# Will this change to a Trainium2 kernel pass its check?

The kernel runs 3 model parts in a row (f5, fnetb, gmlpl) on the 8 cores of one Trainium2 chip. It is written with Tile and Bass and kept as a source tree under src/, which a build step joins into one file. The check builds it, runs it in the instruction-level simulator with the race detector on, and compares the outputs with a reference. The source before the change passes.

## The change

~~~diff
--- a/src/common/consts.py
+++ b/src/common/consts.py
@@ -26,7 +26,7 @@
         self.zeros = env.sb("zeros", [128, 512])
         nc.gpsimd.memset(self.zeros[:], 0.0)
         env.bias_rows = env.sb("bias_rows", [65, BIAS_BYTES // 2])
-        full = env.sb("picks", [128, WIDTH], F32)
+        full = self.picks = env.sb("picks", [128, WIDTH], F32)
         env.stream.load(full, [(full[:], nc.inline_tensor(picks(), name="picks")[:, :])], nc.scalar)
         cut = {name: full[:, lo:lo + width] for name, (lo, width) in COLS.items()}
         self.ident_f, self.same_row = cut["ident"], {1: cut["ident"], 2: cut["same2"], 4: cut["same4"]}
--- a/src/common/ffn.py
+++ b/src/common/ffn.py
@@ -41,8 +41,9 @@
         cut = (size // 128 + 1) // 2
         lo, hi = at // 128, (at + size) // 128
         return [self.turn(s, self.hid, blocks, self.hidT, [token]) for blocks in (range(lo, lo + cut), range(lo + cut, hi)) if len(blocks)]
-    def run(self, x, wup, bup, n_up, wdown, bdown, n_down, extra=None, take=None, warm=0):
-        tiles = [self.xT, self.hid, self.hidT, *self.t_ps, *self.up_ps, self.down_ps, x]
+    def run(self, x, wup, bup, n_up, wdown, bdown, n_down, extra=None, take=None, uses=(), warm=0):
+        tiles = [self.xT, self.hid, self.hidT, *self.t_ps, *self.up_ps, self.down_ps, x,
+                 wup, bup, wdown, bdown, "ident", *uses, *(["zeros"] if warm else [])]
         blocks, zeros = self.W // 128, self.env.consts.zeros
         with Section(self.env, self.tag, tiles) as s:
             cut = (blocks + 1) // 2
--- a/src/common/section.py
+++ b/src/common/section.py
@@ -1,7 +1,10 @@
+from src.common.stream import Blocks, Row
 SETS = 3
 class Section:
     def __init__(self, env, name, tiles):
-        self.env, self.nc, self.name, self.tiles = env, env.nc, name, list(tiles)
+        self.env, self.nc, self.name, self.tiles = env, env.nc, name, []
+        for tile in tiles:
+            self.touch(tile)
         if not hasattr(env, "section_sems"):
             env.section_sems = [{e: env.tc.alloc_semaphore(f"sec{i}_{e}") for e in ("pe", "act", "dve")} for i in range(SETS)]
             env.sections = 0
@@ -20,9 +23,16 @@
             if n and not error[0]:
                 self.done.setdefault((self.sems[engine], n), []).extend(t[:] for t in self.tiles)
         return self.guard.__exit__(*error)
-    def touch(self, tile):
-        if all(tile is not t for t in self.tiles):
-            self.tiles.append(tile)
+    def touch(self, used):
+        if isinstance(used, str):
+            used = [getattr(self.env.consts, used)]
+        elif isinstance(used, Row):
+            used = [self.env.bias_rows, self.env.consts.ones]
+        elif isinstance(used, Blocks):
+            used = used.tiles
+        else:
+            used = [used]
+        self.tiles += [tile for tile in used if all(tile is not t for t in self.tiles)]
     def mark(self, engine, instruction):
         instruction.then_inc(self.sems[engine], 1)
         self.marked[engine] += 1
--- a/src/common/split.py
+++ b/src/common/split.py
@@ -55,7 +55,7 @@
 def block(env, tag, every, wup, bup, wdown, width, banks):
     b = Split(env, tag, 6, banks)
     hidT, part = env.sb(f"{tag}_hidT", [128, 3, T]), env.sb(f"{tag}_part", [128, 2, width])
-    with Section(env, tag, [b.xT, hidT, part, every]) as s:
+    with Section(env, tag, [b.xT, hidT, part, every, wup, bup, wdown, "ident"]) as s:
         tokens = b.turn(s, every)
         b.partial(s, part, hidT, wdown, width, b.inner(s, hidT, wup, 6, bup, tokens))
     return part
--- a/src/f5/attention.py
+++ b/src/f5/attention.py
@@ -75,7 +75,8 @@
         self.free["o"] = self.valued = s.mark("act", copy)
     def run(self):
         slots = {1: self.out["late"][:, 0:2], 2: self.out["late"][:, 2:4], 0: self.out["early"][:, 0:2]}
-        tiles = [*self.q, *self.k, self.v, self.neg, self.rec, *self.p, *self.s_ps, *self.e_ps, self.m_ps, self.o_ps]
+        tiles = [*self.q, *self.k, self.v, self.neg, self.rec, *self.p, *self.s_ps, *self.e_ps, self.m_ps, self.o_ps,
+                 self.xT, self.wm, self.row_v, "ident", "ones"]
         with Section(self.env, "attention", tiles) as s:
             self.values(s, 0)
             self.maximum(s, 0, 0)
--- a/src/f5/block.py
+++ b/src/f5/block.py
@@ -46,7 +46,7 @@
     nc.vector.tensor_scalar(h[:], x1[:], mv[:, 0:1], mv[:, 1:2], ALU.subtract, ALU.mult)
     yield
     core = ffn.Ffn(env, name, group.G, W, 2 * W, banks)
-    ps = core.run(h, w["wup"], w["bup"], 8, w["wdown"], w["bdown"], 16, take=modulated(nc, group, *columns), warm=keep_warm // 2)
+    ps = core.run(h, w["wup"], w["bup"], 8, w["wdown"], w["bdown"], 16, take=modulated(nc, group, *columns[:2]), uses=columns[2:], warm=keep_warm // 2)
     yield
     nc.vector.tensor_tensor(tmp[:], ps[:, 0:W], gate_f[:], ALU.mult)
     y = env.sb(f"y_{name}", [n, 1024])
--- a/src/f5/layer.py
+++ b/src/f5/layer.py
@@ -41,7 +41,7 @@
     col, row_v = qkv.constants(env, *w["qkv"], m0)
     qkv.run(env, xT, wm, col, *tables, heads)
     both = modulation.halves(env, rows)
-    return Attention(env, *heads, xT, wm, row_v), both, (scale, cols[:, 24:32])
+    return Attention(env, *heads, xT, wm, row_v), both, (scale, cols[:, 24:32], scale, cols)
 def run(env, ex):
     w = env.w
     heads = qkv.open_heads(env)
--- a/src/gmlpl/layer.py
+++ b/src/gmlpl/layer.py
@@ -18,7 +18,7 @@
     got = ex.gather("side_got", row[:], "R s t -> S (R s) t")
     yield
     gateT = env.sb("gateT", [128, 3, 256])
-    with Section(env, "gate", [b.xT, gateT]) as s:
+    with Section(env, "gate", [b.xT, gateT, wgate, bgate]) as s:
         b.free = [None] * 4
         b.inner(s, gateT, wgate, 8, bgate, [])
     yield
--- a/src/gmlpl/leave.py
+++ b/src/gmlpl/leave.py
@@ -4,7 +4,7 @@
 from src.gmlpl.enter import residual
 def send(env, ex, zT, wout):
     b, part = split.Split(env, "gm2", 0, (0, 1, 2, 6)), env.sb("gm_part", [128, 2, C.D])
-    with Section(env, "leave", [zT, part]) as s:
+    with Section(env, "leave", [zT, part, wout]) as s:
         b.partial(s, part, zT, wout, C.D, [])
     return ex.scatter("part_got", part[:])
 def finish(env, ex, got, bout, y1):
--- a/src/gmlpl/spatial.py
+++ b/src/gmlpl/spatial.py
@@ -7,7 +7,7 @@
     nc, k = env.nc, env.consts
     side, st = env.sb("side", [128, 2, C.MINE]), env.fp("side_st", [128, 2, 6])
     row = env.fp("side_row", [12, 128])
-    with Section(env, "side", [b.xT, every, side, st]) as s:
+    with Section(env, "side", [b.xT, every, side, st, wside, bside, "ident", "picks"]) as s:
         tokens, taken = b.turn(s, every), []
         for q in range(2):
             ps, i = b.bank(s)
~~~

## Review

The diff widens the tile lists given to Section and lets touch accept names, Row and Blocks. The first question is how src/common/section.py uses its tiles list on entry and on exit.

~~~text
$ cat -n src/common/section.py | sed -n '1,80p'
1	SETS = 3
2	class Section:
3	    def __init__(self, env, name, tiles):
4	        self.env, self.nc, self.name, self.tiles = env, env.nc, name, list(tiles)
5	        if not hasattr(env, "section_sems"):
6	            env.section_sems = [{e: env.tc.alloc_semaphore(f"sec{i}_{e}") for e in ("pe", "act", "dve")} for i in range(SETS)]
7	            env.sections = 0
8	        self.sems = env.section_sems[env.sections % SETS]
9	        env.sections += 1
10	        self.engines = {"pe": env.nc.tensor, "act": env.nc.scalar, "dve": env.nc.vector}
11	        self.marked = dict.fromkeys(self.sems, 0)
12	        self.seen = {e: dict.fromkeys(self.sems, 0) for e in self.sems}
13	        self.done = {}
14	    def __enter__(self):
15	        self.guard = self.env.tc.tile_critical(name=self.name, done=self.done)
16	        self.guard.__enter__()
17	        return self
18	    def __exit__(self, *error):
19	        for engine, n in self.marked.items():
20	            if n and not error[0]:
21	                self.done.setdefault((self.sems[engine], n), []).extend(t[:] for t in self.tiles)
22	        return self.guard.__exit__(*error)
23	    def touch(self, tile):
24	        if all(tile is not t for t in self.tiles):
25	            self.tiles.append(tile)
26	    def mark(self, engine, instruction):
27	        instruction.then_inc(self.sems[engine], 1)
28	        self.marked[engine] += 1
29	        return engine, self.marked[engine]
30	    def need(self, engine, *tokens):
31	        latest = {}
32	        for token in tokens:
33	            if token is not None:
34	                latest[token[0]] = max(latest.get(token[0], 0), token[1])
35	        for source, value in latest.items():
36	            if self.seen[engine][source] < value:
37	                self.engines[engine].wait_ge(self.sems[source], value)
38	                self.seen[engine][source] = value
39	    def ready(self, token, *tiles):
40	        self.done.setdefault((self.sems[token[0]], token[1]), []).extend(t[:] for t in tiles)
~~~

section.py lines 18 to 22 give every listed tile, as t[:], to done under each engine's last mark. What do the documentation pages say of tile_critical and its done argument, and on which lines?

~~~text
$ grep -rnE 'tile_critical|done=|critical' docs
(library or docs, not printed)
~~~

section.py shows a touch method that until now takes one tile. The diff makes it import Blocks and Row from src/common/stream.py. What are Blocks and Row, do they have the tiles attribute used, and does stream.py import section.py back?

~~~text
$ cat -n src/common/stream.py | sed -n '1,80p'
1	from concourse import mybir
2	RING = 24
3	RUN = 1024
4	BIAS_ROWS = {
5	    "bup0": (0, 0, 3072), "bout": (0, 3072, 1024), "bup": (32, 0, 2048), "bo": (32, 2048, 1024), "bdown": (32, 3072, 1024),
6	    "bdown0": (64, 0, 768), "b1up": (64, 768, 384), "b1down": (64, 1152, 768), "bside": (64, 1920, 384), "bgate": (64, 2304, 384),
7	}
8	BIAS_BYTES = 8192
9	class Stream:
10	    def __init__(self, env):
11	        self.env = env
12	        self.sems = [env.tc.alloc_semaphore(f"stream{i}") for i in range(RING)]
13	        self.n, self.gate = 0, None
14	    def load(self, tile, pieces, engine=None, run=None):
15	        if engine is self.env.nc.gpsimd:
16	            for dst, src in pieces:
17	                engine.dma_start(dst, src)
18	            return
19	        sem, gate, self.gate = self.sems[self.n % RING], self.gate, None
20	        self.n += 1
21	        with self.env.tc.tile_critical(name=f"load{self.n}", done={(sem, 16 * len(pieces)): [tile[:]]}) as section:
22	            if gate is not None:
23	                info = mybir.DependencyInfo(mybir.DependencyClass.Sync, mybir.DependencyReason.DATA)
24	                self.env.tc.add_manual_dep(section, gate.ins.name, info, reason="the exchange has the DMA engines first")
25	            for dst, src in pieces:
26	                (engine or self.env.nc.sync).dma_start(dst, src, max_dma_last_dim=run).then_inc(sem, 16)
27	    def hold(self, ins):
28	        self.gate = ins
29	    def row(self, name, src):
30	        line, at, width = BIAS_ROWS[name]
31	        view = self.env.bias_rows[line:line + 1, at:at + width]
32	        self.env.nc.sync.dma_start(view, src.rearrange("(a n) -> a n", a=1))
33	        return Row(view, self.env.consts.ones[line:line + 1, :])
34	class Row:
35	    def __init__(self, view, ones):
36	        self.view, self._ones = view, ones
37	    def __call__(self, col, width):
38	        return self.view[:, col:col + width]
39	    def ones(self, n):
40	        return self._ones[:, 0:n]
41	class Blocks:
42	    def __init__(self, name, n_k, width, step, first, last):
43	        self.name, self.n_k, self.width, self.step, self.last = name, n_k, width, step, last
44	        n = n_k // step
45	        self.first = [first] * n if isinstance(first, str) else first
46	        self.tiles = [None] * n
47	    def plan(self):
48	        return [(f"{self.name}.{i}", 2 * self.step * self.width, first, self.last) for i, first in enumerate(self.first)]
49	    def entries(self, key, engine=None):
50	        stages = list(dict.fromkeys(self.first))
51	        return [(stage, self.name, lambda env, stage=stage: self.load(env, env.ins[key], stage, engine)) for stage in stages]
52	    def load(self, env, src, stage=None, engine=None):
53	        for i, first in enumerate(self.first):
54	            if stage in (None, first):
55	                lo, tile = 128 * self.step * i, env.sb(f"{self.name}.{i}", [128, self.step, self.width])
56	                rows = src[lo:lo + 128 * self.step, :].rearrange("(k p) n -> p k n", p=128)
57	                run = None
58	                if self.step == 1 and self.width > RUN:
59	                    tile_view, rows = tile[:, 0, :], rows[:, 0, :]
60	                    run = max(r for r in (512, 768, 1024) if self.width % r == 0)
61	                env.stream.load(tile, [(tile[:] if run is None else tile_view, rows)], engine and getattr(env.nc, engine), run)
62	                self.tiles[i] = tile
63	        return self
64	    def __call__(self, k, col, width):
65	        return self.tiles[k // self.step][:, k % self.step, col:col + width]
66	def packed_row(env, name, key, groups, width):
67	    t = env.sb(name, [128, width])
68	    env.stream.load(t, [(t[:], env.ins[key].rearrange("(g a n) -> g a n", g=groups, a=1).to_broadcast([groups, 128 // groups, width]))])
69	    return t
~~~

stream.py lines 31 to 62 show Row views, the bias_rows tile, and Blocks.tiles as None entries until load fills them; stream.py imports only mybir at line 1, so no import back. The documentation grep pointed to 02-tile.md lines 118 to 160. What do done lists do to listed and unlisted tiles?

~~~text
$ cat -n docs/trainium-docs/programming-models/02-tile.md | sed -n '114,172p'
(library or docs, not printed)
~~~

stream.py lines 31 and 33 show Row views of bias_rows and consts.ones. The diff names ident, ones, zeros and picks as attributes of consts. Does consts.py hold an attribute of each name, and is each a whole tile or a view of one?

~~~text
$ cat -n src/common/consts.py | sed -n '1,60p'
1	import numpy as np
2	from src.common.env import BF, F32
3	from src.common.stream import BIAS_BYTES
4	COLS = {"ident": (0, 128), "same2": (128, 128), "same4": (256, 128), "apart2": (384, 12), "apart4": (396, 24)}
5	WIDTH = 420
6	PLAN = [
7	    ("picks", 4 * WIDTH, "start", "end"), ("ident", 256, "start", "end"), ("ones", 1024, "start", "end"),
8	    ("ones_f", 64, "start", "end"), ("zeros", 1024, "start", "end"), ("minus_half", 32, "start", "end"),
9	    ("fold_f", 256, "f5_norm", "f5_ffn"), ("fold", 128, "f5_norm", "end"), ("bias_rows", BIAS_BYTES, "start", "end"),
10	]
11	def picks():
12	    p = np.arange(128)
13	    m = np.zeros((128, WIDTH), np.float32)
14	    m[:, 0:128] = np.eye(128)
15	    for groups in (2, 4):
16	        n = 128 // groups
17	        lo, _ = COLS[f"same{groups}"]
18	        m[:, lo:lo + 128] = p[:, None] % n == p[None, :] % n
19	        lo, width = COLS[f"apart{groups}"]
20	        m[:, lo:lo + width] = np.repeat(p[:, None] // n == np.arange(groups)[None, :], 6, axis=1)
21	    return m
22	class Consts:
23	    def __init__(self, env, urgent):
24	        nc = env.nc
25	        urgent()
26	        self.zeros = env.sb("zeros", [128, 512])
27	        nc.gpsimd.memset(self.zeros[:], 0.0)
28	        env.bias_rows = env.sb("bias_rows", [65, BIAS_BYTES // 2])
29	        full = env.sb("picks", [128, WIDTH], F32)
30	        env.stream.load(full, [(full[:], nc.inline_tensor(picks(), name="picks")[:, :])], nc.scalar)
31	        cut = {name: full[:, lo:lo + width] for name, (lo, width) in COLS.items()}
32	        self.ident_f, self.same_row = cut["ident"], {1: cut["ident"], 2: cut["same2"], 4: cut["same4"]}
33	        self.apart = {g: cut[f"apart{g}"].rearrange("p (g s) -> p g s", s=6) for g in (2, 4)}
34	        self.ones = env.sb("ones", [128, 512])
35	        nc.vector.memset(self.ones[:], 1.0)
36	        self.ones_f = env.sb("ones_f", [1, 16], F32)
37	        nc.vector.memset(self.ones_f[:], 1.0)
38	        self.minus_half = env.sb("minus_half", [128, 8], F32)
39	        nc.vector.memset(self.minus_half[:], -0.5)
40	        self.ident = env.sb("ident", [128, 128])
41	    def cast(self, env):
42	        env.nc.scalar.copy(self.ident[:], self.ident_f)
43	    def late(self, env):
44	        m = np.zeros((128, 2, 32), np.float32)
45	        for p in range(16):
46	            for q in range(2):
47	                m[p::16, q, 2 * p + q] = 1.0
48	        full = env.sb("fold_f", [128, 64], F32)
49	        env.stream.load(full, [(full[:], env.nc.inline_tensor(m.reshape(128, 64), name="fold_picks")[:, :])])
50	        self.fold = env.sb("fold", [128, 2, 32])
51	        return full
52	    def finish(self, env, full):
53	        env.nc.gpsimd.tensor_copy(self.fold[:].rearrange("p q m -> p (q m)"), full[:])
~~~

consts.py lines 26 to 40 show zeros, picks, ones and ident are whole env.sb results. The documentation says that drains remain when a context-written tensor goes unlisted, among other cases. The open hazards: an access left behind its engine's last mark, and an incomplete list. Which accesses in split.py are marked, and which follow the last mark?

~~~text
$ cat -n src/common/split.py | sed -n '1,70p'
1	from src.common import packed
2	from src.common.env import ACT, BF
3	from src.common.section import Section
4	T = 256
5	class Split:
6	    def __init__(self, env, tag, n_blocks, banks):
7	        self.env, self.nc, self.tag, self.n_blocks, self.banks = env, env.nc, tag, n_blocks, banks
8	        self.xT = env.sb(f"{tag}_xT", [128, n_blocks, 2, 128]) if n_blocks else None
9	        self.ps = [env.ps(f"{tag}_ps{i}", bank) for i, bank in enumerate(banks)]
10	        self.free, self.used = [None] * len(banks), 0
11	    def bank(self, s):
12	        i = self.used % len(self.ps)
13	        self.used += 1
14	        s.touch(self.ps[i])
15	        s.need("pe", self.free[i])
16	        return self.ps[i], i
17	    def turn(self, s, every):
18	        tokens, half = [], self.n_blocks // 2
19	        for part, engine in enumerate(("act", "dve")):
20	            ps, i = self.bank(s)
21	            view = ps[:].bitcast(BF)[:, 0:half * 256].rearrange("p (k q t) -> p k q t", k=half, q=2)
22	            for k in range(half):
23	                for q in range(2):
24	                    lo = 128 * (half * part + k)
25	                    mm = self.nc.tensor.transpose(view[:, k, q, :], every[:, q, lo:lo + 128], self.env.consts.ident[:])
26	            s.need(engine, s.mark("pe", mm))
27	            copy = self.nc.scalar.copy if engine == "act" else self.nc.vector.tensor_copy
28	            self.free[i] = s.mark(engine, copy(self.xT[:, half * part:half * part + half], view))
29	            tokens.append(self.free[i])
30	        return tokens
31	    def inner(self, s, out, w, n_k, bias, tokens):
32	        last = []
33	        for c in range(3):
34	            ps, i = self.bank(s)
35	            self.nc.tensor.matmul(ps[:, 0:T], bias(128 * c, 128), bias.ones(T), start=True, stop=False)
36	            s.need("pe", *tokens)
37	            for k in range(n_k):
38	                mm = self.nc.tensor.matmul(ps[:, 0:T], w(k, 128 * c, 128), self.xT[:, k].rearrange("p q t -> p (q t)"), start=False, stop=k == n_k - 1)
39	            s.need("act", s.mark("pe", mm))
40	            self.free[i] = s.mark("act", self.nc.scalar.activation(out[:, c, :], ps[:, 0:T], ACT.Gelu_apprx_tanh))
41	            last.append(self.free[i])
42	        return last
43	    def partial(self, s, part, zT, w, width, tokens):
44	        half = width // 2
45	        s.need("pe", *tokens)
46	        for q in range(2):
47	            for n in range(2):
48	                ps, i = self.bank(s)
49	                for c in range(3):
50	                    mm = self.nc.tensor.matmul(ps[:, 0:half], zT[:, c, 128 * q:128 * q + 128], w(c, half * n, half), start=c == 0, stop=c == 2)
51	                engine = ("dve", "act")[n]
52	                s.need(engine, s.mark("pe", mm))
53	                copy = self.nc.scalar.copy if n else self.nc.vector.tensor_copy
54	                self.free[i] = s.mark(engine, copy(part[:, q, half * n:half * n + half], ps[:, 0:half]))
55	def block(env, tag, every, wup, bup, wdown, width, banks):
56	    b = Split(env, tag, 6, banks)
57	    hidT, part = env.sb(f"{tag}_hidT", [128, 3, T]), env.sb(f"{tag}_part", [128, 2, width])
58	    with Section(env, tag, [b.xT, hidT, part, every]) as s:
59	        tokens = b.turn(s, every)
60	        b.partial(s, part, hidT, wdown, width, b.inner(s, hidT, wup, 6, bup, tokens))
61	    return part
62	def fold(env, ps, got, width, bias, extra):
63	    w = width // 4
64	    packed.rows_by_weight(env.nc, ps, 4, w, w, lambda q: env.consts.fold[:, q, :], lambda q, col, size: got[:, q, col:col + size], 2, bias, extra)
~~~

The diff gives ffn.run the weights, the biases, ident, the uses list and, when warm, zeros. In src/common/ffn.py, which engine reads each operand and does a mark follow the last instruction of each engine, including the warm ones?

~~~text
$ cat -n src/common/ffn.py | sed -n '1,80p'
1	from src.common import packed
2	from src.common.env import ACT, BF
3	from src.common.section import Section
4	def pick(xT, groups, blocks):
5	    n = 128 // groups
6	    return lambda k: xT[:, k % blocks, n * (k // blocks):n * (k // blocks) + n]
7	class Ffn:
8	    def __init__(self, env, tag, groups, width, hidden, banks):
9	        self.env, self.nc, self.tag, self.G, self.W, self.H = env, env.nc, tag, groups, width, hidden
10	        self.chunks = [(at, min(512, hidden - at)) for at in range(0, hidden, 512)]
11	        self.t_ps = [env.ps(f"{tag}_t{i}", banks[i], (128, 4, 128), BF) for i in range(2)]
12	        self.up_ps = [env.ps(f"{tag}_u{i}", banks[2 + i]) for i in range(len(self.chunks))]
13	        self.down_ps = env.ps(f"{tag}_d", banks[5])
14	        self.xT = env.sb(f"{tag}_xT", [128, width // 128, 128])
15	        self.hid, self.hidT = env.sb(f"{tag}_hid", [128, hidden]), env.sb(f"{tag}_hidT", [128, hidden // 128, 128])
16	        self.free, self.turns = [None, None], 0
17	    def turn(self, s, src, blocks, out, tokens, take=None):
18	        i = self.turns % 2
19	        self.turns += 1
20	        ps, engine = self.t_ps[i], ("dve", "act")[i]
21	        s.need("pe", self.free[i], *tokens)
22	        for j in blocks:
23	            mm = self.nc.tensor.transpose(ps[:, j - blocks.start, :], src[:, 128 * j:128 * j + 128], self.env.consts.ident[:])
24	        s.need(engine, s.mark("pe", mm))
25	        if take is None:
26	            copy = self.nc.scalar.copy if engine == "act" else self.nc.vector.tensor_copy
27	            last = copy(out[:, blocks.start:blocks.stop, :], ps[:, 0:len(blocks), :])
28	        else:
29	            for j in blocks:
30	                last = take(engine, j, out[:, j, :], ps[:, j - blocks.start, :])
31	        self.free[i] = s.mark(engine, last)
32	        return self.free[i]
33	    def up(self, s, c, n_k, wup, bup, tokens):
34	        at, size = self.chunks[c]
35	        s.need("pe", *tokens)
36	        mm = packed.rows_by_weight(self.nc, self.up_ps[c], self.G, size, self.H, pick(self.xT, self.G, self.W // 128), wup, n_k, bup, at=at)
37	        s.need("act", s.mark("pe", mm))
38	        return s.mark("act", self.nc.scalar.activation(self.hid[:, at:at + size], self.up_ps[c][:, 0:size], ACT.Gelu_apprx_tanh))
39	    def turn_hidden(self, s, c, token):
40	        at, size = self.chunks[c]
41	        cut = (size // 128 + 1) // 2
42	        lo, hi = at // 128, (at + size) // 128
43	        return [self.turn(s, self.hid, blocks, self.hidT, [token]) for blocks in (range(lo, lo + cut), range(lo + cut, hi)) if len(blocks)]
44	    def run(self, x, wup, bup, n_up, wdown, bdown, n_down, extra=None, take=None, warm=0):
45	        tiles = [self.xT, self.hid, self.hidT, *self.t_ps, *self.up_ps, self.down_ps, x]
46	        blocks, zeros = self.W // 128, self.env.consts.zeros
47	        with Section(self.env, self.tag, tiles) as s:
48	            cut = (blocks + 1) // 2
49	            ins = [self.turn(s, x, b, self.xT, [], take) for b in (range(0, cut), range(cut, blocks)) if len(b)]
50	            gelus, outs = [], []
51	            for c in range(len(self.chunks)):
52	                gelus.append(self.up(s, c, n_up, wup, bup, ins))
53	                if c >= 1:
54	                    outs += self.turn_hidden(s, c - 1, gelus[c - 1])
55	            for _ in range(warm):
56	                self.nc.tensor.matmul(self.down_ps[:], zeros[:, 0:128], zeros[:], start=True, stop=True)
57	            outs += self.turn_hidden(s, len(self.chunks) - 1, gelus[-1])
58	            s.need("pe", *outs)
59	            lhs = pick(self.hidT, self.G, self.H // 128)
60	            mm = packed.rows_by_weight(self.nc, self.down_ps, self.G, self.W, self.W, lhs, wdown, n_down, bdown, extra)
61	            s.mark("pe", mm)
62	        return self.down_ps
63	def plan(tag, width, hidden, first, last):
64	    return [(f"{tag}_xT", 2 * width, first, last), (f"{tag}_hid", 2 * hidden, first, last), (f"{tag}_hidT", 2 * hidden, first, last)]
~~~

The diff adds xT, wm, row_v, ident and ones to the attention section. In src/f5/attention.py, which tiles does each engine read or write, and does a mark on that engine follow the last one of each?

~~~text
$ cat -n src/f5/attention.py | sed -n '1,80p'
1	from concourse import mybir
2	from src.common.env import ACT, ALU, F32
3	from src.common.section import Section
4	from src.f5 import config as C
5	UNITS = [(h, g) for g in (1, 2, 0) for h in range(2)]
6	def cols(g, q):
7	    return slice(256 * g + q, 256 * g + 256, 2)
8	class Attention:
9	    def __init__(self, env, q, k, v, xT, wm, row_v):
10	        self.env, self.nc, self.q, self.k, self.v, self.xT, self.wm, self.row_v = env, env.nc, q, k, v, xT, wm, row_v
11	        self.neg, self.rec = env.sb("neg_m", [128, 12]), env.sb("rec", [128, 2, 2, 1], F32)
12	        self.p = [env.sb(f"p{h}", [128, 6, C.T]) for h in range(2)]
13	        self.out = {g.name: env.sb(f"mix_{g.name}", [128, g.slots, 128]) for g in (C.LATE, C.EARLY)}
14	        self.s_ps = [env.ps(f"s_ps{i}", 2 * i, (128, 2, 512)) for i in range(2)]
15	        self.e_ps = [env.ps(f"e_ps{i}", 4 + i, (128, 2, 256)) for i in range(2)]
16	        self.m_ps, self.o_ps = env.ps("m_ps", 6, (1, 2, 128)), env.ps("o_ps", 7)
17	        self.free = {}
18	        self.maxed, self.rowed, self.weighed, self.multiplied, self.valued = {}, {}, {}, {}, None
19	        self.exps = 0
20	    def maximum(self, s, unit, j):
21	        (h, g), ps = UNITS[unit], self.s_ps[j]
22	        s.need("pe", self.free.get(f"s{j}"))
23	        for u in range(2):
24	            mm = self.nc.tensor.matmul(ps[:, u, 0:384], self.q[h][:, cols(g, j)], self.k[h][:, 384 * u:384 * u + 384], start=True, stop=True)
25	        s.need("dve", s.mark("pe", mm))
26	        at = 2 * unit + j
27	        red = self.nc.vector.tensor_reduce(self.neg[:, at:at + 1], ps[:, :, 0:384], mybir.AxisListType.XY, ALU.max, negate=True)
28	        self.free[f"s{j}"] = self.maxed[unit, j] = s.mark("dve", red)
29	    def append(self, s, unit):
30	        h, g = UNITS[unit]
31	        s.need("pe", self.maxed[unit, 0], self.maxed[unit, 1], self.free.get("m"))
32	        for j in range(2):
33	            mm = self.nc.tensor.matmul(self.m_ps[:, j, :], self.neg[:, 2 * unit + j:2 * unit + j + 1], self.env.consts.ident[:], start=True, stop=True)
34	        s.need("act", s.mark("pe", mm))
35	        row = self.q[h][64:65, 256 * g:256 * g + 256].rearrange("a (p q) -> a q p", q=2)
36	        self.free["m"] = self.rowed[unit] = s.mark("act", self.nc.scalar.copy(row, self.m_ps[:]))
37	    def weights(self, s, unit, tiles):
38	        h, g = UNITS[unit]
39	        tokens = slice(256 * g, 256 * g + 256)
40	        for i in tiles:
41	            b = self.exps % 2
42	            self.exps += 1
43	            s.need("pe", self.rowed[unit], self.free.get(f"e{b}"))
44	            for j in range(2):
45	                r = slice(128 * (i + j), 128 * (i + j) + 128)
46	                mm = self.nc.tensor.matmul(self.e_ps[b][:, j, :], self.k[h][:, r], self.q[h][:, tokens], start=True, stop=True)
47	            s.need("act", s.mark("pe", mm))
48	            exp = self.nc.scalar.activation(self.p[h][:, i:i + 2, tokens], self.e_ps[b][:], ACT.Exp, scale=0.125)
49	            self.free[f"e{b}"] = self.weighed[unit] = s.mark("act", exp)
50	    def product(self, s, unit):
51	        (h, g), ps = UNITS[unit], self.o_ps[:, 0:260].rearrange("p (q h e) -> p q h e", q=2, h=2)
52	        s.need("pe", self.weighed[unit], self.valued, self.free.get("o"))
53	        for j in range(2):
54	            for i in range(6):
55	                mm = self.nc.tensor.matmul(ps[:, j, h, :], self.p[h][:, i, cols(g, j)], self.v[:, i, h, :], start=i == 0, stop=i == 5)
56	        self.multiplied[unit] = s.mark("pe", mm)
57	    def finish(self, s, unit, out):
58	        ps = self.o_ps[:, 0:260].rearrange("p (q h e) -> p q h e", q=2, h=2)
59	        s.need("dve", self.multiplied[unit])
60	        s.need("dve", s.mark("dve", self.nc.vector.reciprocal(self.rec[:], ps[:, :, :, 64:65])))
61	        rec = self.rec[:].to_broadcast([128, 2, 2, 64])
62	        div = self.nc.vector.tensor_tensor(out.rearrange("p q (h e) -> p q h e", h=2), ps[:, :, :, 0:64], rec, ALU.mult)
63	        self.free["o"] = s.mark("dve", div)
64	        return self.free["o"]
65	    def values(self, s, lo):
66	        ps = self.o_ps[:, 0:256].rearrange("p (i e) -> p i e", i=2)
67	        s.need("pe", self.free.get("o"))
68	        for i in range(2):
69	            r = slice(128 * (lo + i), 128 * (lo + i) + 128)
70	            self.nc.tensor.matmul(ps[:, i, :], self.env.consts.ones[0:1, 0:128], self.row_v[:], start=True, stop=False)
71	            for k in range(8):
72	                mm = self.nc.tensor.matmul(ps[:, i, :], self.xT[:, k, r], self.wm[:, k, 256:384], start=False, stop=k == 7)
73	        s.need("act", s.mark("pe", mm))
74	        copy = self.nc.scalar.copy(self.v[:, lo:lo + 2, :, 0:64], ps.rearrange("p i (h e) -> p i h e", h=2))
75	        self.free["o"] = self.valued = s.mark("act", copy)
76	    def run(self):
77	        slots = {1: self.out["late"][:, 0:2], 2: self.out["late"][:, 2:4], 0: self.out["early"][:, 0:2]}
78	        tiles = [*self.q, *self.k, self.v, self.neg, self.rec, *self.p, *self.s_ps, *self.e_ps, self.m_ps, self.o_ps]
79	        with Section(self.env, "attention", tiles) as s:
80	            self.values(s, 0)
~~~

The print of src/f5/attention.py stopped at line 80, inside the section that opens at line 79. What does the rest of that body do, and what does its last mark on each engine cover?

~~~text
$ cat -n src/f5/attention.py | sed -n '80,130p'
80	            self.values(s, 0)
81	            self.maximum(s, 0, 0)
82	            self.maximum(s, 0, 1)
83	            self.maximum(s, 1, 0)
84	            for unit in range(7):
85	                if unit < 2:
86	                    self.values(s, 2 * unit + 2)
87	                if unit < 6:
88	                    self.append(s, unit)
89	                if unit < 5:
90	                    self.maximum(s, unit + 1, 1)
91	                if unit < 6:
92	                    self.weights(s, unit, (0, 2))
93	                if unit >= 1:
94	                    self.product(s, unit - 1)
95	                if unit < 4:
96	                    self.maximum(s, unit + 2, 0)
97	                if unit < 6:
98	                    self.weights(s, unit, (4,))
99	                if unit >= 1 and UNITS[unit - 1][0] == 1:
100	                    g = UNITS[unit - 1][1]
101	                    token = self.finish(s, unit - 1, slots[g])
102	                    if g != 1:
103	                        s.ready(token, self.out["late" if g else "early"])
104	        return self.out
~~~

The diff adds wside, bside, ident and picks to the side section of src/gmlpl/spatial.py. Which tiles does the side section use, and is each one of them in the new list?

~~~text
$ cat -n src/gmlpl/spatial.py | sed -n '1,60p'
1	from src.common import norms
2	from src.common.section import Section
3	from src.common.warm import warm
4	from src.common.env import ACT, ALU, F32
5	from src.gmlpl import config as C
6	def side_columns(env, b, every, wside, bside):
7	    nc, k = env.nc, env.consts
8	    side, st = env.sb("side", [128, 2, C.MINE]), env.fp("side_st", [128, 2, 6])
9	    row = env.fp("side_row", [12, 128])
10	    with Section(env, "side", [b.xT, every, side, st]) as s:
11	        tokens, taken = b.turn(s, every), []
12	        for q in range(2):
13	            ps, i = b.bank(s)
14	            nc.tensor.matmul(ps[:, 0:C.MINE], bside.ones(128), bside(0, C.MINE), start=True, stop=False)
15	            s.need("pe", *tokens)
16	            for j in range(8):
17	                mm = nc.tensor.matmul(ps[:, 0:C.MINE], b.xT[:, j, q, :], wside(j, 0, C.MINE), start=False, stop=j == 7)
18	            s.need("act", s.mark("pe", mm))
19	            b.free[i] = s.mark("act", nc.scalar.activation(side[:, q, :], ps[:, 0:C.MINE], ACT.Gelu_apprx_tanh))
20	            s.need("dve", b.free[i])
21	            taken.append(s.mark("dve", nc.vector.bn_stats(st[:, q, :], side[:, q, :])))
22	        ps, i = b.bank(s)
23	        s.need("pe", *taken)
24	        mm = nc.tensor.transpose(ps[0:12, 0:128], st[:].rearrange("p q s -> p (q s)"), k.ident_f[:])
25	        s.need("dve", s.mark("pe", mm))
26	        b.free[i] = s.mark("dve", nc.vector.tensor_copy(row[:], ps[0:12, 0:128]))
27	        s.ready(b.free[i], row)
28	    return side, row
29	def run(env, side, got, gateT, wposT, bpos, g_s, b_s):
30	    nc, k = env.nc, env.consts
31	    ps = env.ps("side_back", 6, (128, 8, 2, 6))
32	    nc.tensor.transpose(ps[:].rearrange("p r q s -> p (r q s)"), got[:], k.ident_f[0:96, 0:96])
33	    warm(env, 8, 7)
34	    every = env.sb("side_ev", [128, 2, 8, 6], F32)
35	    nc.vector.tensor_copy(every[:].rearrange("p q r s -> p r q s"), ps[:])
36	    mv = env.sb("side_mv", [128, 2, 2], F32)
37	    for q in range(2):
38	        nc.vector.bn_aggr(mv[:, q, :], every[:, q, :, :].rearrange("p r s -> p (r s)"))
39	    root = env.sb("side_rs", [128, 2], F32)
40	    norms.rstd(env, root[:], mv[:, :, 1], C.EPS)
41	    norm = env.sb("side_n", [128, 2, C.MINE])
42	    tmp = env.sb("side_tmp", [128, 2, C.MINE])
43	    for q in range(2):
44	        nc.vector.scalar_tensor_tensor(tmp[:, q, :], side[:, q, :], mv[:, q, 0:1], g_s[:], ALU.subtract, ALU.mult)
45	    for q in range(2):
46	        nc.vector.scalar_tensor_tensor(norm[:, q, :], tmp[:, q, :], root[:, q:q + 1], b_s[:], ALU.mult, ALU.add)
47	    zT = env.sb("zT", [128, 3, C.T])
48	    for c in range(3):
49	        ps = env.ps(f"mixed_ps{c}", 3 + c)
50	        nc.tensor.matmul(ps[:, 0:C.T], k.ones[0:1, 0:128], bpos[:].rearrange("a q p -> a (q p)"), start=True, stop=False)
51	        for q in range(2):
52	            nc.tensor.matmul(ps[:, 0:C.T], norm[:, q, 128 * c:128 * c + 128], wposT[:, q, :], start=False, stop=q == 1)
53	        nc.vector.tensor_tensor(zT[:, c, :], ps[:, 0:C.T], gateT[:, c, :], ALU.mult)
54	    return zT
~~~

The section bodies of split.py, ffn.py, attention.py, spatial.py all end each engine on a marked instruction in the lines read. The diff passes columns[2:] as uses in src/f5/block.py and four columns from src/f5/layer.py. Which tiles does take read in block.py?

~~~text
$ cat -n src/f5/block.py | sed -n '1,75p'
1	from src.common import ffn, norms, packed
2	from src.common.cores import own_rows
3	from src.common.env import ACT, ALU, BF, F32
4	from src.common.warm import warm
5	from src.f5 import config as C
6	def load_rows(env, group):
7	    x = env.sb(f"x_{group.name}", [128, group.W])
8	    env.stream.load(x, own_rows(x, env.ins["f5_x"], group.first, group.n_sets, env.pid, group.G))
9	    return x
10	def turned_mix(env, group, got, banks):
11	    nc = env.nc
12	    mixT = env.sb(f"mixT_{group.name}", [128, 8, group.rows])
13	    for g in range(group.n_sets):
14	        ps = env.ps(f"got_ps{g}_{group.name}", banks[g], (128, 2, 128), BF)
15	        for q in range(2):
16	            nc.tensor.transpose(ps[:, q, :], got[:, 2 * g + q, :], env.consts.ident[:])
17	        out = mixT[:, :, 32 * g:32 * g + 32].rearrange("e r (p q) -> e q r p", q=2)
18	        (nc.scalar.copy if g else nc.vector.tensor_copy)(out, ps[:].rearrange("e q (r p) -> e q r p", r=8))
19	    return mixT
20	def modulated(nc, group, scale, shift):
21	    n, nb = group.rows, group.W // 128
22	    def take(engine, j, out, turned):
23	        for g in range(group.G):
24	            kt, at = nb * g + j, slice(n * g, n * g + n)
25	            if engine == "act":
26	                last = nc.scalar.activation(out[:, at], turned[:, at], ACT.Identity, bias=shift[:, kt:kt + 1], scale=scale[:, kt:kt + 1])
27	            else:
28	                last = nc.vector.tensor_scalar(out[:, at], turned[:, at], scale[:, kt:kt + 1], shift[:, kt:kt + 1], ALU.mult, ALU.add)
29	        return last
30	    return take
31	def run(env, group, got, x, gates, columns, w, banks, keep_warm):
32	    nc, n, W, name = env.nc, group.rows, group.W, group.name
33	    gate_a, gate_f = gates
34	    nb = W // 128
35	    mixT = turned_mix(env, group, got, banks)
36	    ps = env.ps(f"o_ps_{name}", banks[2])
37	    packed.rows_by_weight(nc, ps, group.G, W, W, lambda k: mixT[:, k, :], w["wo"], 8, w["bo"])
38	    yield
39	    tmp, x1 = env.fp(f"tmp_{name}", [128, W]), env.fp(f"x1_{name}", [128, W])
40	    nc.vector.tensor_tensor(tmp[:], ps[:, 0:W], gate_a[:], ALU.mult)
41	    nc.vector.tensor_tensor(x1[:], tmp[:], x[:], ALU.add)
42	    warm(env, keep_warm)
43	    mv = norms.stats(env, x1[:], group.G, f"ln_{name}", banks[0], keep_warm)
44	    norms.rstd(env, mv[:, 1:2], mv[:, 1:2], C.EPS)
45	    h = env.sb(f"h_{name}", [128, W])
46	    nc.vector.tensor_scalar(h[:], x1[:], mv[:, 0:1], mv[:, 1:2], ALU.subtract, ALU.mult)
47	    yield
48	    core = ffn.Ffn(env, name, group.G, W, 2 * W, banks)
49	    ps = core.run(h, w["wup"], w["bup"], 8, w["wdown"], w["bdown"], 16, take=modulated(nc, group, *columns), warm=keep_warm // 2)
50	    yield
51	    nc.vector.tensor_tensor(tmp[:], ps[:, 0:W], gate_f[:], ALU.mult)
52	    y = env.sb(f"y_{name}", [n, 1024])
53	    for lo, hi in ((0, 512), (512, 768), (768, 1024)):
54	        for g in range(lo // W, -(-hi // W)):
55	            a, b = max(lo, W * g), min(hi, W * g + W)
56	            at, c = slice(n * g, n * g + n), slice(a - W * g, b - W * g)
57	            nc.vector.tensor_tensor(y[:, a:b], tmp[at, c], x1[at, c], ALU.add)
58	        if lo == 512:
59	            yield y
60	    return y
61	def store(env, group, every, first, width):
62	    for g in range(group.n_sets):
63	        lo = 256 * (group.first + g)
64	        rows = env.outs[0][lo:lo + 256, first:first + width].rearrange("(p q) c -> p q c", q=2)
65	        env.nc.sync.dma_start(rows, every[:, 2 * g:2 * g + 2, 0:width])
~~~

block.py lines 20 to 30 show take reads scale and shift. ffn.py lines 36 and 60 hand weights, biases and extra to packed.rows_by_weight. Which instructions does that function issue, and does it return the last one for the mark to stand on?

~~~text
$ cat -n src/common/packed.py | sed -n '1,50p'
1	def rows_by_weight(nc, ps, groups, width, stride, lhs, rhs, n_k, bias=None, extra=None, at=0):
2	    n = 128 // groups
3	    terms = []
4	    for g in range(groups):
5	        col = g * stride + at
6	        mine = [(lhs(k), rhs(k, col, width), 0, width) for k in range(n_k)]
7	        if bias is not None:
8	            mine.insert(0, (bias.ones(n), bias(col, width), 0, width))
9	        if extra is not None:
10	            mine = mine[:-1] + extra(g) + mine[-1:]
11	        terms.append(mine)
12	    for k in range(max(map(len, terms))):
13	        for g in range(groups):
14	            if k < len(terms[g]):
15	                left, right, lo, size = terms[g][k]
16	                out = ps(g) if callable(ps) else ps
17	                mm = nc.tensor.matmul(out[g * n:(g + 1) * n, lo:lo + size], left, right, start=k == 0, stop=k == len(terms[g]) - 1)
18	    return mm
19	def two(first, second, n_k):
20	    return lambda k, col, width: (first if k < n_k else second)(k % n_k, col, width)
21	def row_picks(ident, src, rows, lo, width):
22	    return [(ident[0:src.shape[0], rows.start:rows.stop], src[:, lo:lo + width], 0, width)]
23	def picks(ident, src, n, w, rows, lo, width):
24	    out, at = [], lo
25	    while at < lo + width:
26	        piece, c = divmod(at, w)
27	        size = min(w - c, lo + width - at)
28	        out.append((ident[:, piece * n + rows.start:piece * n + rows.stop], src[:, c:c + size], at - lo, size))
29	        at += size
30	    return out
~~~

packed.py lines 12 to 18 issue the matmuls of the groups in turn and return the last one. Still open are the bank handover and completion order of the grouped PE matmuls. What does the check return for the changed kernel?

## Verdict

1. The change lists the read operands of the bodies in done. The documentation keeps drains if done omits a tensor that the context writes, among other cases, so the drains likely vanish and section marks alone release tiles.
2. Incomplete list: attention.py 20-75, split.py 17-54, spatial.py 10-27, ffn.py 17-61 with block.py 20-30 were compared with the new lists; banks come through split.py 14, out tiles and row through ready. No omission was found.
3. Access behind a mark: those bodies mark each engine's last instruction. For the late tile, the token of the ready at attention.py 103 follows both late writes, groups in the order 1, 2, 0 (line 5). Closed. The down product marks only its last matmul (packed.py 12-18, ffn.py 61); up at line 37 relies on the same, so completion order across groups likely holds.
4. Types: stream.py 31-62 give Row or Blocks, filled before use; consts.py 26-40 give whole tiles.
5. Reused bytes and banks rest on Tile's tracking, not read; open, the largest risk, likely ordered since the lists are complete.

Forecast: passes.

## The check

~~~text
tile_stack_f5_fnetb_gmlpl.py: 35 modules, 1454 lines
Relative error of output 0 in the simulator: 2.514e-03
Relative error of output 1 in the simulator: 4.560e-03
Relative error of output 2 in the simulator: 5.998e-03
1 passed
~~~

## What the pass rests on

The check passed, so the open items of pool tracking and grouped PE order did no harm in this run, though a pass does not show why. Among the marks read, the one at ffn.py line 61 stands alone behind the down product that later DVE code reads. Does the mark at line 61 alone hold that reader back once drains are gone?

The mark at ffn.py line 61 raises PE's listed value past the down product of line 60. If the full lists removed the drain, this value alone tells Tile that down_ps is written. Without it, PE's last mark is that of the final hidden transposes in turn, so nc.vector.tensor_tensor at block.py line 51 should wait only for these and for the ACT and DVE copies, and should read down_ps while the matmuls still write it. With a drain still there, the run should pass.

~~~diff
--- a/src/common/ffn.py
+++ b/src/common/ffn.py
@@ -59,7 +59,6 @@
             s.need("pe", *outs)
             lhs = pick(self.hidT, self.G, self.H // 128)
             mm = packed.rows_by_weight(self.nc, self.down_ps, self.G, self.W, self.W, lhs, wdown, n_down, bdown, extra)
-            s.mark("pe", mm)
         return self.down_ps
 def plan(tag, width, hidden, first, last):
     return [(f"{tag}_xT", 2 * width, first, last), (f"{tag}_hid", 2 * hidden, first, last), (f"{tag}_hidT", 2 * hidden, first, last)]
~~~

The build should succeed and the run should stop, likely with a PsumBankConflict between a PE matmul into the late group's down_ps and the DVE tensor_tensor that reads it.

~~~text
tile_stack_f5_fnetb_gmlpl.py: 35 modules, 1453 lines
E   concourse.bass_interp.WorkerRaceCondition: Worker process crashed during simulation: 1 (exit code 1), 2 (exit code 1), 3 (exit code 1), 4 (exit code 1), 5 (exit code 1), 6 (exit code 1), 7 (exit code 1), 8 (exit code 1)
E   Worker 1 raised bass_rust.PsumBankConflict: PSUM bank conflict (core 0): DVE READ(late_d_1190) and the earlier PE WRITE(late_d_1190) both use PSUM bank 7, partitions 0-31, and nothing orders them: the earlier instruction is PE instruction #704 and engine DVE is only synchronized with PE instructions through #703. Two engines may not access one 2048-byte PSUM bank within the same 32-partition quadrant at the same time, reads included and whether or not their bytes overlap (here partitions 0-63 on PE and 0-127 on DVE): the bank is one single-ported RAM per partition and the hardware does not arbitrate. On trn2 the NEFF runs to completion and NRT reports TRAINIUM_NC_ERROR_TYPE_PSUM_COLLISION (NRT_EXEC_COMPLETED_WITH_ERR, code 1004), a colliding read can return corrupted data and a colliding Activation or DVE write is mostly dropped; measured for every pairing of a PE write, an Activation read or write and a DVE read or write in one block, clean across quadrants and across banks. Order the two with a semaphore wait, or put them on different banks. (neuron-cc's scheduler fences such p
E   Prior Instruction I-1276 :  PE Matmult wait:S[sec1_act]>=5 out=[dt.float32@late_d_1190_set:[[512, 64], [1, 512]]] in=[dt.bfloat16@bias_rows_144_set+134144:[[4096, 1], [1, 512]], dt.bfloat16@ones_150_set+16384:[[512, 1], [1, 64]]] start_tensor_calc=True stop_tensor_calc=False tile_size=(32, 64) tile_position=(32, 0)  layer=timed_kernel
E   Current Instruction I-1314 : DVE TensorTensor wait:S[PE_88]>=231 out=[dt.float32@tmp_late_1105_set:[[512, 128], [1, 512]]] in=[dt.float32@late_d_1190_set:[[512, 128], [1, 512]], dt.float32@gate_f_late_997_set:[[512, 128], [1, 512]]] op=AluOpType.mult  update:S[DVE_88]++1 layer=timed_kernel
E   Prior WRITE AP: PhysicalAccessPattern(ap=[[512, 64], [1, 512]], offset=0, dtype=dt.float32, dynamic_ap_info=None, memref='late_d_1190', memsetref='late_d_1190_set', shape_register=None, bass_ap=None)
E   Current READ AP: PhysicalAccessPattern(ap=[[512, 128], [1, 512]], offset=0, dtype=dt.float32, dynamic_ap_info=None, memref='late_d_1190', memsetref='late_d_1190_set', shape_register=None, bass_ap=None)
E   Prior Instruction Traceback:
E     File "test_sim_stack_f5_fnetb_gmlpl.py", line 1161, in test_tile_stack_f5_fnetb_gmlpl
E       _rtest()
E     File "test_sim_stack_f5_fnetb_gmlpl.py", line 867, in test_tile_stack_f5_fnetb_gmlpl
E       _ret = tile_stack_f5_fnetb_gmlpl_kernel(tc, ins, outs)
E     File "src/main.py:8, in tile_stack_f5_fnetb_gmlpl_kernel
E       schedule__run(tc, ins, outs)
E     File "src/schedule.py:24, in schedule__run
E       every, late, early = f5_layer__run(env, ex)
E     File "src/f5/layer.py:62, in f5_layer__run
E       next(late)
E     File "src/f5/block.py:49, in f5_block__run
E       ps = core.run(h, w["wup"], w["bup"], 8, w["wdown"], w["bdown"], 16, take=f5_block__modulated(nc, group, *columns[:2]), uses=columns[2:], warm=keep_warm // 2)
E     File "src/common/ffn.py:61, in run
E       mm = common_packed__rows_by_weight(self.nc, self.down_ps, self.G, self.W, self.W, lhs, wdown, n_down, bdown, extra)
E     File "src/common/packed.py:17, in common_packed__rows_by_weight
E       mm = nc.tensor.matmul(out[g * n:(g + 1) * n, lo:lo + size], left, right, start=k == 0, stop=k == len(terms[g]) - 1)
E   Current Instruction Traceback:
E     File "test_sim_stack_f5_fnetb_gmlpl.py", line 1161, in test_tile_stack_f5_fnetb_gmlpl
E       _rtest()
E     File "test_sim_stack_f5_fnetb_gmlpl.py", line 867, in test_tile_stack_f5_fnetb_gmlpl
E       _ret = tile_stack_f5_fnetb_gmlpl_kernel(tc, ins, outs)
E     File "src/main.py:8, in tile_stack_f5_fnetb_gmlpl_kernel
E       schedule__run(tc, ins, outs)
E     File "src/schedule.py:24, in schedule__run
E       every, late, early = f5_layer__run(env, ex)
E     File "src/f5/layer.py:65, in f5_layer__run
E       y_late = next(late)
E     File "src/f5/block.py:51, in f5_block__run
E       nc.vector.tensor_tensor(tmp[:], ps[:, 0:W], gate_f[:], common_env__ALU.mult)
E   (The other workers' errors are in this exception's `raised`, and on stderr.)
1 failed
~~~

## Why

In src/common/section.py, lines 18 to 22 put each listed tile into done under the last mark of each engine that has marks. ffn.py lists down_ps and marks PE behind the down product (line 61 as printed, line 62 after the change). With that mark removed, worker 1 raised PsumBankConflict: the DVE tensor_tensor of block.py line 51 read late_d in bank 7, synchronized with PE only through instruction #703, while the earlier write was #704, a matmul of the down product. The runs do not isolate the effect of the longer lists, since the mark was not removed from the source before the change.

To carry away: the source before the change and the changed version passed with the PE mark behind the down product; without it, the changed version failed at that DVE read.

Read before the verdict: src/common/section.py:1-80, src/common/stream.py:1-80, docs/trainium-docs/programming-models/02-tile.md:114-172, src/common/consts.py:1-60, src/common/split.py:1-70, src/common/ffn.py:1-80, src/f5/attention.py:1-80, src/f5/attention.py:80-130, src/gmlpl/spatial.py:1-60, src/f5/block.py:1-75, src/common/packed.py:1-50.
